# Will this change to a Trainium2 kernel pass its check?

The kernel runs 3 model parts in a row (stable3, qwenmoe, mobilellm) on the 8 cores of one Trainium2 chip. It is written with Tile and Bass and kept as a source tree under src/, which a build step joins into one file. The check builds it, runs it in the instruction-level simulator with the race detector on, and compares the outputs with a reference. The source before the change passes.

## The change

~~~diff
--- a/src/common/arena.py
+++ b/src/common/arena.py
@@ -3,7 +3,7 @@
 from src.common.kit import BF16, F32
 FIXED = {
     "tab32": ([128, WIDTH], F32), "tab16": ([128, WIDTH], BF16), "place": ([128, 4, 96], BF16), "minus_half": ([128, 12], F32),
-    "stat": ([128, 64], F32), "x_all": ([96, 2560], BF16), "vec1": ([128, 2, 20], BF16), "vec1f": ([128, 2, 20], F32),
+    "stat": ([128, 64], F32), "x_all": ([96, 2560], BF16), "vec_in": ([10, 512], BF16), "rows": ([9, 848], BF16), "gates_in": ([96, 3], BF16), "vec1f": ([128, 2, 20], F32),
     "hid1": ([128, 7, 96], BF16), "y0": ([128, 512], BF16), "gain2": ([128, 512], BF16), "gates": ([128, 3, 96], F32),
     "hid2": ([128, 12, 96], BF16), "part_a": ([96, 1152], BF16), "part_o": ([96, 1408], BF16),
     "got_a": ([96, 1152], BF16), "got_o": ([96, 1408], BF16), "y1a": ([96, 384], BF16), "y1b": ([64, 448], BF16), "y0r": ([32, 512], BF16),
@@ -21,11 +21,11 @@
     },
     "high": {
         "got1": (0, [96, 2048], BF16), "h2": (4096, [128, 512], BF16), "h2_all": (5120, [96, 2048], BF16), "ht2": (9216, [128, 16, 96], BF16),
-        "silu2": (12288, [128, 2, 288], F32), "tmp2": (14592, [128, 288], F32), "sq2": (15744, [128, 512], F32), "place32": (17792, [128, 4, 96], F32),
+        "silu2": (12288, [128, 2, 288], F32), "tmp2": (14592, [128, 288], F32), "sq2": (15744, [128, 512], F32), "place32": (17792, [128, 4, 96], F32), "turn_parts": (9216, [128, 2, 128], F32),
         "gotf": (0, [48, 8, 144], BF16), "gq": (5120, [48, 1922], BF16), "out0": (9216, [96, 2560], BF16), "out1": (14336, [96, 2048], BF16),
     },
 }
-RING = 96 * 1024
+RING = 120 * 1024
 def size_of(shape, dtype):
     n = 4 if dtype == F32 else 2
     for d in shape[1:]:
--- a/src/common/consts.py
+++ b/src/common/consts.py
@@ -1,5 +1,4 @@
 import numpy as np
-from src.common.kit import BF16, F32, ds
 WIDTHS = {"ident": 128, "eighth": 96, "same32": 128, "ones": 128, "fold12": 32, "fold6": 128, "spread4": 128,
           "lift": 128, "own6": 6}
 AT, WIDTH = {}, 0
@@ -27,32 +26,8 @@
     for n in range(4):
         cols.append((p // 32 == n) & (r < 12) & (c == 42 + r // 6 * 48 + r % 6))
     return np.ascontiguousarray(np.concatenate(cols, axis=1).astype(np.float32))
-def setup(kit):
-    nc, ins, mem = kit.nc, kit.ins, kit.mem
-    src = kit.table = nc.inline_tensor(table(), name="table")
-    nc.gpsimd.memset(mem["minus_half"][:], -0.5)
-    nc.scalar.dma_start(out=mem["tab32"][:], in_=src[:, 0:WIDTH])
-    for i, name in enumerate(("stable3_g_m", "stable3_b_m")):
-        nc.scalar.dma_start(out=mem["vec1"][:, i, :].rearrange("p (c j) -> p c j", j=4),
-                            in_=ins[name].rearrange("(c p j) -> p c j", p=128, j=4))
-    nc.vector.tensor_copy(out=mem["tab16"][:], in_=mem["tab32"][:])
-    nc.vector.tensor_copy(out=mem["vec1f"][:], in_=mem["vec1"][:])
-    kit.c32 = {n: mem["tab32"][:, a:a + WIDTHS[n]] for n, a in AT.items()}
-    kit.c16 = {n: mem["tab16"][:, a:a + WIDTHS[n]] for n, a in AT.items()}
-def late_setup(kit):
-    nc, ins, mem, bank = kit.nc, kit.ins, kit.mem, kit.mem.bank
-    core = nc.scalar.partition_id()
-    nc.scalar.dma_start(out=mem["place32"][:], in_=kit.table[:, WIDTH:].rearrange("p (n c) -> p n c", n=4)[:, :, ds(42 - core * 6, 96)])
-    nc.gpsimd.tensor_copy(out=mem["place"][:], in_=mem["place32"][:])
-    g = mem["gain2"]
-    with kit.tc.tile_pool(name="late", bufs=1) as pool:
-        raw = pool.tile([4, 512], BF16, name="g2raw")
-        nc.scalar.dma_start(out=raw[:], in_=ins["qwenmoe_g_m"].rearrange("(n f) -> n f", n=4))
-        nc.tensor.matmul(bank[0][:], lhsT=kit.c16["spread4"][:4, :], rhs=raw[:], start=True, stop=True)
-        nc.scalar.copy(out=g[:], in_=bank[0][:])
-        gates = pool.tile([96, 3], BF16, name="gates_in")
-        nc.scalar.dma_start(out=gates[:], in_=ins["qwenmoe_gates"][:, :])
-        for e in range(3):
-            nc.tensor.matmul(bank[1][:, 96 * e:96 * e + 96], lhsT=gates[:, e:e + 1].broadcast_to([96, 128]), rhs=kit.c16["ident"][:96, 0:96], start=True, stop=True)
-        nc.vector.tensor_copy(out=mem["gates"][:].rearrange("p e t -> p (e t)"), in_=bank[1][:, 0:288])
+def embed(kit):
+    kit.table = kit.nc.inline_tensor(table(), name="table")
+    kit.c32 = {n: kit.mem["tab32"][:, a:a + WIDTHS[n]] for n, a in AT.items()}
+    kit.c16 = {n: kit.mem["tab16"][:, a:a + WIDTHS[n]] for n, a in AT.items()}
 
--- a/src/common/exchange.py
+++ b/src/common/exchange.py
@@ -1,7 +1,10 @@
 from src.common.kit import CORES, F32
 ALL = [list(range(CORES))]
+def _open(kit, dst):
+    kit.exchanges = getattr(kit, "exchanges", 0) + 1
+    return kit.tc.collective(replica_groups=ALL, shared_outs=[dst[:]], sems=1, stream=f"x{kit.exchanges}")
 def rows_to_owners(kit, dst, src):
-    with kit.tc.collective(replica_groups=ALL, shared_outs=[dst[:]], sems=1) as cc:
+    with _open(kit, dst) as cc:
         (came,) = cc.sems
         n = 0
         for half in range(2):
@@ -9,7 +12,7 @@
             n += cc.remote_dma_broadcast_einops(dst[rows, :], src[rows, :], remote_sem=came, rearrange="R (S t) n -> S (R t) n", sizes={"t": 6})
         cc.wait_inc(came, n, acquire=[dst[:]])
 def rows_to_all(kit, dst, src, blocks, width, first=0):
-    with kit.tc.collective(replica_groups=ALL, shared_outs=[dst[:]], sems=1) as cc:
+    with _open(kit, dst) as cc:
         (came,) = cc.sems
         n = 0
         for b in range(blocks):
@@ -19,22 +22,22 @@
                                                     remote_sem=came, repeat="R t n -> S (R t) n")
         cc.wait_inc(came, n, acquire=[dst[:]])
 def features_to_owners(kit, dst, src, width):
-    with kit.tc.collective(replica_groups=ALL, shared_outs=[dst[:]], sems=1) as cc:
+    with _open(kit, dst) as cc:
         (came,) = cc.sems
         n = cc.remote_dma_broadcast_einops(dst[:], src[0:48, :], remote_sem=came, rearrange="R q (S n) -> S q R n", sizes={"n": width})
         cc.wait_inc(came, n, acquire=[dst[:]])
 def sequences_to_owners(kit, dst, src):
-    with kit.tc.collective(replica_groups=ALL, shared_outs=[dst[:]], sems=1) as cc:
+    with _open(kit, dst) as cc:
         (came,) = cc.sems
         n = cc.remote_dma_broadcast_einops(dst[:].bitcast(F32), src[:].bitcast(F32), remote_sem=came, rearrange="R (S t) n -> S (R t) n", sizes={"t": 6})
         cc.wait_inc(came, n, acquire=[dst[:]])
 def slots_to_all(kit, dst, src):
-    with kit.tc.collective(replica_groups=ALL, shared_outs=[dst[:]], sems=1) as cc:
+    with _open(kit, dst) as cc:
         (came,) = cc.sems
         n = cc.remote_dma_broadcast_einops(dst[:], src[:], remote_sem=came, repeat="R p f -> S p R f")
         cc.wait_inc(came, n, acquire=[dst[:]])
 def slots_to_owners(kit, dst, src):
-    with kit.tc.collective(replica_groups=ALL, shared_outs=[dst[:]], sems=1) as cc:
+    with _open(kit, dst) as cc:
         (came,) = cc.sems
         n = cc.remote_dma_broadcast_einops(dst[:], src[:], remote_sem=came, rearrange="R p (S f) -> S p R f", sizes={"S": 8})
         cc.wait_inc(came, n, acquire=[dst[:]])
--- /dev/null
+++ b/src/common/vectors.py
@@ -0,0 +1,59 @@
+from src.common.consts import WIDTH
+from src.common.kit import ALU, ds
+from src.common.lines import section
+SPREAD, TURN, GATES = 0, 1, 2
+def load(kit):
+    nc, ins, mem, small = kit.nc, kit.ins, kit.mem, kit.lines["small"]
+    rows = mem["rows"]
+    for dst, src in (
+        (rows[0:4, 0:512], ins["qwenmoe_g_m"].rearrange("(n f) -> n f", n=4)),
+        (rows[0:9, 512:640], ins["mobilellm_g_m"].rearrange("(k p) -> k p", p=128)),
+        (rows[0:1, 640:784], ins["mobilellm_g_a"].rearrange("(o f) -> o f", o=1)),
+        (rows[0:1, 784:816], ins["mobilellm_cos"][:, :]),
+        (rows[0:1, 816:848], ins["mobilellm_sin"][:, :]),
+        (mem["gates_in"][:], ins["qwenmoe_gates"][:, :]),
+    ):
+        small.inc(nc.scalar.dma_start(out=dst, in_=src), 16)
+    core = nc.gpsimd.partition_id()
+    placed = kit.table[:, WIDTH:].rearrange("p (n c) -> p n c", n=4)[:, :, ds(42 - core * 6, 96)]
+    kit.lines["place"].inc(nc.gpsimd.dma_start(out=mem["place32"][:], in_=placed), 16)
+def spread(kit):
+    nc, mem, lines = kit.nc, kit.mem, kit.lines
+    pe, act, dve, pool = (lines[n] for n in ("pe", "act", "dve", "pool"))
+    rows, c16, c32, bank = mem["rows"], kit.c16, kit.c32, mem.bank
+    with section(kit, "vectors") as sec:
+        lines["small"].wait(nc.tensor, lines["small"].total)
+        first = pe.inc(nc.tensor.matmul(bank[SPREAD][:], lhsT=c16["spread4"][:4, :], rhs=rows[0:4, 0:512], start=True, stop=True))
+        one = c16["ident"][0:1, 0:1]
+        nc.tensor.matmul(bank[TURN][:, 64:65], lhsT=rows[0:1, 640:768], rhs=one, start=True, stop=True)
+        nc.tensor.matmul(bank[TURN][:16, 65:66], lhsT=rows[0:1, 768:784], rhs=one, start=True, stop=True)
+        nc.tensor.matmul(bank[TURN][:, 66:75], lhsT=rows[0:9, 512:640], rhs=c16["ident"][:9, 0:9], start=True, stop=True)
+        second = pe.inc(nc.tensor.matmul(bank[TURN][:, 0:64], lhsT=c16["ones"][0:1, :], rhs=rows[0:1, 784:848], start=True, stop=True))
+        for e in range(3):
+            mm = nc.tensor.matmul(bank[GATES][:, 96 * e:96 * e + 96], lhsT=mem["gates_in"][:, e:e + 1].broadcast_to([96, 128]),
+                                  rhs=c16["ident"][:96, 0:96], start=True, stop=True)
+        third = pe.inc(mm)
+        pe.wait(nc.scalar, first)
+        act.inc(nc.scalar.copy(out=mem["gain2"][:], in_=bank[SPREAD][:]))
+        pe.wait(nc.vector, second)
+        parts = mem["turn_parts"]
+        for k, name in enumerate(("ident", "lift")):
+            angle = bank[TURN][:, 32 * k:32 * k + 32].rearrange("p (o f) -> p o f", o=1).broadcast_to([128, 4, 32])
+            made = nc.vector.tensor_tensor(out=parts[:, k].rearrange("p (n f) -> p n f", n=4), in0=c32[name].rearrange("p (n f) -> p n f", n=4),
+                                           in1=angle, op=ALU.mult)
+        made = dve.inc(made)
+        nc.vector.tensor_copy(out=mem["ga"][:, 0:1], in_=bank[TURN][:, 64:65])
+        nc.vector.tensor_copy(out=mem["ga"][:16, 1:2], in_=bank[TURN][:16, 65:66])
+        nc.vector.tensor_copy(out=mem["gm"][:], in_=bank[TURN][:, 66:75])
+        dve.wait(nc.vector, made)
+        dve.inc(nc.vector.tensor_tensor(out=mem["turn"][:], in0=parts[:, 0], in1=parts[:, 1], op=ALU.add))
+        pe.wait(nc.scalar, third)
+        act.inc(nc.scalar.copy(out=mem["gates"][:].rearrange("p e t -> p (e t)"), in_=bank[GATES][:, 0:288]))
+        lines["place"].wait(nc.scalar, 16)
+        act.inc(nc.scalar.copy(out=mem["place"][:], in_=mem["place32"][:]))
+        for line in (act, dve):
+            for name in ("rows", "gates_in", "gain2", "turn", "turn_parts", "ga", "gm", "gates", "place", "place32", "tab16", "tab32"):
+                sec.ends(line, line.total, mem[name])
+            for b in (SPREAD, TURN, GATES):
+                sec.ends(line, line.total, bank[b])
+
--- a/src/mobilellm/setup.py
+++ /dev/null
@@ -1,28 +0,0 @@
-from src.common.kit import ALU, BF16, F32
-def run(kit):
-    nc, ins, mem, bank = kit.nc, kit.ins, kit.mem, kit.mem.bank
-    nc.gpsimd.memset(mem["sparse"][:], 0.0)
-    nc.gpsimd.memset(mem["kt"][:], 0.0)
-    with kit.tc.tile_pool(name="mo_setup", bufs=1) as pool:
-        ones = pool.tile([1, 128], BF16, name="ones_row")
-        nc.vector.memset(ones[:], 1.0)
-        both = pool.tile([1, 64], BF16, name="angles")
-        nc.scalar.dma_start(out=both[:, 0:32], in_=ins["mobilellm_cos"][:, :])
-        nc.scalar.dma_start(out=both[:, 32:64], in_=ins["mobilellm_sin"][:, :])
-        nc.tensor.matmul(bank[7][:, 0:64], lhsT=ones[:], rhs=both[:], start=True, stop=True)
-        a = pool.tile([128, 2, 128], F32, name="turn_parts")
-        for k, name in enumerate(("ident", "lift")):
-            angle = bank[7][:, 32 * k:32 * k + 32].rearrange("p (o f) -> p o f", o=1).broadcast_to([128, 4, 32])
-            nc.vector.tensor_tensor(out=a[:, k].rearrange("p (n f) -> p n f", n=4), in0=kit.c32[name].rearrange("p (n f) -> p n f", n=4), in1=angle,
-                                    op=ALU.mult)
-        nc.vector.tensor_tensor(out=mem["turn"][:], in0=a[:, 0], in1=a[:, 1], op=ALU.add)
-        low = pool.tile([128, 2], BF16, name="ga_in")
-        nc.scalar.dma_start(out=low[:, 0:1], in_=ins["mobilellm_g_a"][0:128].rearrange("(p o) -> p o", o=1))
-        nc.scalar.dma_start(out=low[:16, 1:2], in_=ins["mobilellm_g_a"][128:144].rearrange("(p o) -> p o", o=1))
-        nc.vector.tensor_copy(out=mem["ga"][:, 0:1], in_=low[:, 0:1])
-        nc.vector.tensor_copy(out=mem["ga"][:16, 1:2], in_=low[:16, 1:2])
-        rows = pool.tile([9, 128], BF16, name="gm_in")
-        nc.scalar.dma_start(out=rows[:], in_=ins["mobilellm_g_m"].rearrange("(k p) -> k p", p=128))
-        nc.tensor.matmul(bank[7][:, 128:137], lhsT=rows[:], rhs=kit.c16["ident"][:9, 0:9], start=True, stop=True)
-        nc.vector.tensor_copy(out=mem["gm"][:], in_=bank[7][:, 128:137])
-
--- a/src/qwenmoe/layer.py
+++ b/src/qwenmoe/layer.py
@@ -5,6 +5,8 @@
     mem, lines = kit.mem, kit.lines
     with section(kit, "qwenmoe") as sec:
         kit.stream.issue(upto)
+        kit.lines["pool"].inc(kit.nc.gpsimd.memset(mem["sparse"][:], 0.0))
+        kit.lines["pool"].inc(kit.nc.gpsimd.memset(mem["kt"][:], 0.0))
         ready = flip.run(kit)
         down.seed(kit, DOWN_A, A)
         read, hid = [(0, lines["dve"].entry)] * 2, [lines["dve"].entry]
@@ -19,6 +21,8 @@
         done = down.matmuls(kit, "a", DOWN_A, A, hid[1:])
         counts = down.store(kit, "a", DOWN_A, A, done, mem["part_a"], 0)
         kit.stream.name_tensors(sec, "qw_gate00", upto)
+        for name in ("sparse", "kt"):
+            sec.ends(lines["pool"], lines["pool"].total, mem[name])
         for line, count in counts.items():
             for name in ("h2_all", "ht2", "silu2", "tmp2", "hid2", "gates", "part_a", "place", "y0", "tab16"):
                 sec.ends(line, count, mem[name])
--- a/src/schedule.py
+++ b/src/schedule.py
@@ -1,11 +1,10 @@
-from src.common import consts, exchange, outputs
+from src.common import consts, exchange, outputs, vectors
 from src.common.arena import Arena
 from src.common.kit import Kit
 from src.common.lines import Line
 from src.common.stream import Stream
 from src.mobilellm import attend, finish, keys, mlp, out, project, residual
 from src.mobilellm import config as mobilellm_config
-from src.mobilellm import setup as mobilellm_setup
 from src.qwenmoe import config as qwenmoe_config
 from src.qwenmoe import head
 from src.qwenmoe import layer as qwenmoe
@@ -21,16 +20,15 @@
     kit = Kit(tc, ins, outs)
     nc = kit.nc
     mem = kit.mem = Arena(nc)
-    kit.lines = {name: Line(tc, name) for name in ("xin", "pe", "act", "dve", "pool")}
+    kit.lines = {name: Line(tc, name) for name in ("xin", "tab", "vin", "small", "place", "pe", "act", "dve", "pool")}
     with mem.stack:
         kit.stream = Stream(kit, loads(ins))
-        consts.setup(kit)
+        consts.embed(kit)
         stable3.run(kit, "qw_up01")
         exchange.rows_to_owners(kit, mem["got1"], mem["part1"])
-        consts.late_setup(kit)
+        vectors.spread(kit)
         head.run(kit)
         exchange.rows_to_all(kit, mem["h2_all"], mem["h2"], 4, 512)
-        mobilellm_setup.run(kit)
         qwenmoe.run(kit, "mo_down")
         exchange.features_to_owners(kit, mem["gotf"], mem["part_a"], mobilellm_config.MINE)
         exchange.rows_to_owners(kit, mem["got_a"], mem["part_a"])
--- a/src/stable3/config.py
+++ b/src/stable3/config.py
@@ -5,6 +5,7 @@
 HID = [128] * 6 + [96]
 GATE, UP = (0, 1), (2, 3)
 FLIP = (4, 5, 6, 7)
+VEC = 0
 DOWN = (4, 5, 6, 7)
 MAIN = 2048
 PER_LOAD = 2
--- a/src/stable3/layer.py
+++ b/src/stable3/layer.py
@@ -1,24 +1,35 @@
+from src.common import vectors
+from src.common.consts import WIDTH
 from src.common.lines import section
 from src.stable3 import down, gate_up, norm
 def run(kit, upto):
     nc, mem, lines = kit.nc, kit.mem, kit.lines
     with section(kit, "stable3") as sec:
         kit.x_ready = lines["xin"].inc(nc.sync.dma_start(out=mem["x_all"][:], in_=kit.ins["stable3_x"][:, :]), 16)
+        lines["tab"].inc(nc.sync.dma_start(out=mem["tab32"][:], in_=kit.table[:, 0:WIDTH]), 16)
+        for i, name in enumerate(("stable3_g_m", "stable3_b_m")):
+            src = kit.ins[name].rearrange("(c f) -> c f", c=5)
+            lines["vin"].inc(nc.scalar.dma_start(out=mem["vec_in"][5 * i:5 * i + 5, :], in_=src), 16)
+        vectors.load(kit)
+        pool = lines["pool"]
+        pool.wait(nc.gpsimd, pool.inc(nc.gpsimd.memset(mem["minus_half"][:], -0.5)))
         kit.stream.issue("st_down3")
         std = norm.stats(kit)
-        ready = norm.flip(kit, std)
+        vec = norm.gains(kit)
+        ready = norm.flip(kit, std, vec)
         up_done = gate_up.matmuls(kit, ready)
         down.seed(kit)
         hid = gate_up.hidden(kit, up_done)
         done = down.matmuls(kit, hid)
         down.store(kit, done)
-        first, last = "st_gate0", "st_down3"
         kit.stream.issue(upto)
-        kit.stream.name_tensors(sec, first, upto)
-        for name in ("x_all", "stat", "z1", "ht1", "silu1", "hid1", "part1", "tab16", "vec1f", "minus_half"):
-            for line in ("act", "dve", "freed"):
-                sec.ends(lines[line], kit.stream.count_of(last) if line == "freed" else lines[line].total, mem[name])
-        for b in range(8):
-            for line in ("act", "dve"):
-                sec.ends(lines[line], lines[line].total, mem.bank[b])
+        kit.stream.name_tensors(sec, "st_gate0", upto)
+        for line in (lines["act"], lines["dve"]):
+            for name in ("x_all", "stat", "z1", "ht1", "silu1", "hid1", "part1", "tab16", "tab32", "vec_in", "vec1f", "minus_half"):
+                sec.ends(line, line.total, mem[name])
+            for b in range(8):
+                sec.ends(line, line.total, mem.bank[b])
+        for name in ("rows", "gates_in"):
+            sec.ends(lines["small"], lines["small"].total, mem[name])
+        sec.ends(lines["place"], 16, mem["place32"])
 
--- a/src/stable3/norm.py
+++ b/src/stable3/norm.py
@@ -1,5 +1,19 @@
 from src.common.kit import ACT, ALU, BF16
-from src.stable3.config import CHUNKS, FLIP, J
+from src.stable3.config import CHUNKS, FLIP, J, VEC
+def gains(kit):
+    nc, mem = kit.nc, kit.mem
+    pe, act, dve = kit.lines["pe"], kit.lines["act"], kit.lines["dve"]
+    kit.lines["tab"].wait(nc.scalar, 16)
+    kit.lines["vin"].wait(nc.tensor, 32)
+    act.wait(nc.tensor, act.inc(nc.scalar.copy(out=mem["tab16"][:], in_=mem["tab32"][:])))
+    ps = mem.bank[VEC][:].bitcast(BF16)
+    for j in range(J):
+        op = nc.tensor.transpose(ps[:, 10 * j:10 * j + 10], mem["vec_in"][:, j:512:J], kit.c16["ident"][:10, 0:10])
+    pe.wait(nc.scalar, pe.inc(op))
+    for v in range(2):
+        src = ps[:, 0:40].rearrange("p (j v c) -> p v c j", j=J, v=2)[:, v]
+        op = nc.scalar.copy(out=mem["vec1f"][:, v, :].rearrange("p (c j) -> p c j", j=J), in_=src)
+    return act.inc(op)
 def stats(kit):
     nc, dve, pool = kit.nc, kit.lines["dve"], kit.lines["pool"]
     x, st = kit.mem["x_all"], kit.mem["stat"]
@@ -13,7 +27,7 @@
     var = dve.inc(nc.vector.tensor_scalar(out=st[:96, 34:35], in0=st[:96, 33:34], scalar1=1e-6, scalar2=None, op0=ALU.add))
     dve.wait(nc.gpsimd, var)
     return pool.inc(nc.gpsimd.tensor_tensor(out=st[:96, 1:2], in0=st[:96, 34:35], in1=kit.mem["minus_half"][:96, 0:1], op=ALU.pow))
-def flip(kit, std):
+def flip(kit, std, vec_ready):
     nc, mem = kit.nc, kit.mem
     pe, dve, act = kit.lines["pe"], kit.lines["dve"], kit.lines["act"]
     x, z, st, ht, vec = mem["x_all"], mem["z1"], mem["stat"], mem["ht1"], mem["vec1f"]
@@ -31,6 +45,8 @@
         flipped = pe.inc(op)
         eng, line = ((nc.vector, dve), (nc.scalar, act))[c % 2]
         pe.wait(eng, flipped)
+        if c < 2:
+            act.wait(eng, vec_ready)
         for j in range(J):
             k = J * c + j
             src = ps[:, 96 * j:96 * j + 96]
~~~

## Review

The change adds raw-counted lines, a vectors section, an overlay tile turn_parts at high offset 9216 and a larger RING. Where does the arena place "high", "low" and fixed tiles and the ring, and how are the bytes counted?

~~~text
$ cat -n src/common/arena.py | sed -n '1,54p'
1	from contextlib import ExitStack
2	from src.common.consts import WIDTH
3	from src.common.kit import BF16, F32
4	FIXED = {
5	    "tab32": ([128, WIDTH], F32), "tab16": ([128, WIDTH], BF16), "place": ([128, 4, 96], BF16), "minus_half": ([128, 12], F32),
6	    "stat": ([128, 64], F32), "x_all": ([96, 2560], BF16), "vec1": ([128, 2, 20], BF16), "vec1f": ([128, 2, 20], F32),
7	    "hid1": ([128, 7, 96], BF16), "y0": ([128, 512], BF16), "gain2": ([128, 512], BF16), "gates": ([128, 3, 96], F32),
8	    "hid2": ([128, 12, 96], BF16), "part_a": ([96, 1152], BF16), "part_o": ([96, 1408], BF16),
9	    "got_a": ([96, 1152], BF16), "got_o": ([96, 1408], BF16), "y1a": ([96, 384], BF16), "y1b": ([64, 448], BF16), "y0r": ([32, 512], BF16),
10	    "xt": ([128, 2, 48], BF16), "xg": ([128, 2, 48], BF16), "sq3": ([128, 2, 48], F32), "ga": ([128, 2], F32), "turn": ([128, 128], BF16),
11	    "gm": ([128, 9], F32), "qk": ([128, 384], BF16), "v_new": ([32, 384], BF16), "qt": ([128, 3, 4, 6], BF16),
12	    "p": ([108, 193], F32), "pb": ([108, 193], BF16), "pt": ([96, 2, 108], BF16), "dg": ([108, 108], BF16), "pn": ([6, 108], BF16),
13	    "mt": ([128, 9, 6], BF16), "xt_own": ([128, 54], BF16), "x2": ([128, 54], F32), "sq4": ([128, 54], F32), "xg4": ([128, 54], F32),
14	    "r4": ([128, 6], F32), "h4": ([128, 54], BF16), "h4_all": ([128, 8, 54], BF16), "silu4": ([128, 144], F32), "hid4": ([128, 3, 48], BF16),
15	    "part4": ([128, 432], BF16), "got4": ([128, 8, 54], BF16), "y2t": ([128, 54], BF16), "y2": ([54, 128], BF16), "out2": ([54, 8, 128], BF16),
16	}
17	ZONES = {
18	    "low": {
19	        "z1": (0, [96, 2560], BF16), "ht1": (5120, [128, 20, 96], BF16), "silu1": (8960, [128, 672], F32), "part1": (11648, [96, 2048], BF16),
20	        "kt": (0, [128, 18, 194], BF16), "sparse": (7008, [128, 18 * 134], BF16), "pq": (11840, [48, 1922], BF16),
21	    },
22	    "high": {
23	        "got1": (0, [96, 2048], BF16), "h2": (4096, [128, 512], BF16), "h2_all": (5120, [96, 2048], BF16), "ht2": (9216, [128, 16, 96], BF16),
24	        "silu2": (12288, [128, 2, 288], F32), "tmp2": (14592, [128, 288], F32), "sq2": (15744, [128, 512], F32), "place32": (17792, [128, 4, 96], F32),
25	        "gotf": (0, [48, 8, 144], BF16), "gq": (5120, [48, 1922], BF16), "out0": (9216, [96, 2560], BF16), "out1": (14336, [96, 2048], BF16),
26	    },
27	}
28	RING = 96 * 1024
29	def size_of(shape, dtype):
30	    n = 4 if dtype == F32 else 2
31	    for d in shape[1:]:
32	        n *= d
33	    return -(-n // 32) * 32
34	class Arena:
35	    def __init__(self, nc):
36	        self.nc, self.stack, self.t = nc, ExitStack(), {}
37	        self.start = -(-nc.sbuf_base // 32) * 32
38	        at = 0
39	        for name, (shape, dtype) in FIXED.items():
40	            self.put(name, shape, dtype, at)
41	            at += size_of(shape, dtype)
42	        for uses in ZONES.values():
43	            for name, (offset, shape, dtype) in uses.items():
44	                self.put(name, shape, dtype, at + offset)
45	            at += max(offset + size_of(shape, dtype) for offset, shape, dtype in uses.values())
46	        self.ring_at = at
47	        self.total = at + RING
48	        self.fence = self.stack.enter_context(nc.sbuf_tensor("arena", [128, self.total // 2], BF16))
49	        self.bank = [self.stack.enter_context(nc.psum_tensor(f"bank{i}", [128, 512], F32)) for i in range(8)]
50	    def put(self, name, shape, dtype, at):
51	        self.t[name] = self.nc.alloc_sbuf_tensor_at(name, shape, dtype, offset=self.start + at)
52	        return self.t[name]
53	    def __getitem__(self, name):
54	        return self.t[name]
~~~

Arena places tiles at start plus at, and ring_at plus RING gives total; the low zone ends at 11648+4096=15744 and the high zone at 17792+1536=19328. What do Line.inc, Line.wait, Line.entry and section do in src/common/lines.py?

~~~text
$ cat -n src/common/lines.py | sed -n '1,28p'
1	from contextlib import contextmanager
2	class Line:
3	    def __init__(self, tc, name):
4	        self.sem = tc.alloc_semaphore(name)
5	        self.name = name
6	        self.total = 0
7	        self.entry = 0
8	    def inc(self, inst, n=1):
9	        inst.then_inc(self.sem, n)
10	        self.total += n
11	        return self.total
12	    def wait(self, engine, count):
13	        engine.wait_ge(self.sem, count - self.entry)
14	class Section:
15	    def __init__(self):
16	        self.done = {}
17	    def ends(self, line, count, *tensors):
18	        self.done.setdefault((line.sem, count - line.entry), []).extend(t[:] for t in tensors)
19	@contextmanager
20	def section(kit, name):
21	    for line in kit.lines.values():
22	        line.entry = line.total
23	    sec = Section()
24	    with kit.tc.tile_critical(name=name, done=sec.done):
25	        yield sec
26	        for line in kit.lines.values():
27	            if line.total > line.entry:
28	                sec.done.setdefault((line.sem, line.total - line.entry), [])
~~~

Line.wait uses count minus entry, and section resets entry and hands done to tile_critical. Which limits for SBUF do the docs state?

~~~text
$ grep -rnE '19[0-9] ?KiB|192 ?K|208 ?K|24 ?MiB|usable_end|196608|212992|SBUF.{0,40}(KiB|KB|MiB|bytes per partition)' docs
(library or docs, not printed)
~~~

The docs give about 208 KiB usable (docs/trainium-docs/memories/01-sbuf.md line 22, table near line 285). What order do stream loads follow on which queue, and what does name_tensors add in src/common/stream.py?

~~~text
$ cat -n src/common/stream.py | sed -n '1,66p'
1	from dataclasses import dataclass, field
2	from src.common.arena import RING, size_of
3	from src.common.kit import BF16
4	from src.common.lines import Line
5	SEMS = 16
6	@dataclass
7	class Load:
8	    name: str
9	    shape: list
10	    pieces: object
11	    tensor: object = None
12	    ready: int = 0
13	    line: object = None
14	    after: int = -1
15	    dmas: list = field(default_factory=list)
16	class Stream:
17	    def __init__(self, kit, loads):
18	        self.kit, self.loads, self.issued, self.released = kit, loads, 0, 0
19	        self.by_name = {ld.name: ld for ld in loads}
20	        self.lines = [Line(kit.tc, f"load{i}") for i in range(SEMS)]
21	        for line in self.lines:
22	            kit.lines[line.name] = line
23	        self.freed = kit.lines["freed"] = Line(kit.tc, "freed")
24	        self.plan()
25	    def plan(self):
26	        at, spans = 0, []
27	        for i, ld in enumerate(self.loads):
28	            n = size_of(ld.shape, BF16)
29	            if at + n > RING:
30	                at = 0
31	            ld.tensor = self.kit.mem.put(f"w{i}", ld.shape, BF16, self.kit.mem.ring_at + at)
32	            over = [k for k, (a, b) in enumerate(spans) if a < at + n and at < b]
33	            ld.after = max([i - SEMS] + over)
34	            spans.append((at, at + n))
35	            at += n
36	        for i in range(1, len(self.loads)):
37	            self.loads[i].after = max(self.loads[i].after, self.loads[i - 1].after)
38	    def issue(self, upto):
39	        sync = self.kit.nc.sync
40	        last = self.loads.index(self.by_name[upto])
41	        while self.issued <= last:
42	            ld = self.loads[self.issued]
43	            line = ld.line = self.lines[self.issued % SEMS]
44	            if ld.after >= 0:
45	                self.freed.wait(sync, ld.after + 1)
46	            for dst, src in ld.pieces(ld.tensor):
47	                ld.ready = line.inc(sync.dma_start(out=dst, in_=src), 16)
48	            self.issued += 1
49	    def wait(self, engine, name):
50	        ld = self.by_name[name]
51	        ld.line.wait(engine, ld.ready)
52	        return ld.tensor
53	    def free(self, inst, name):
54	        assert self.loads[self.released].name == name, (name, self.loads[self.released].name)
55	        self.released += 1
56	        self.freed.inc(inst)
57	    def count_of(self, name):
58	        return self.loads.index(self.by_name[name]) + 1
59	    def name_tensors(self, sec, first, last):
60	        a, b = (self.loads.index(self.by_name[n]) for n in (first, last))
61	        for i in range(a, b + 1):
62	            ld = self.loads[i]
63	            if i < self.released:
64	                sec.ends(self.freed, i + 1, ld.tensor)
65	            elif i < self.issued:
66	                sec.ends(ld.line, ld.ready, ld.tensor)
~~~

In what order does src/schedule.py run the stages and the loads, and which stages come after qwenmoe.run?

~~~text
$ cat -n src/schedule.py | sed -n '1,59p'
1	from src.common import consts, exchange, outputs
2	from src.common.arena import Arena
3	from src.common.kit import Kit
4	from src.common.lines import Line
5	from src.common.stream import Stream
6	from src.mobilellm import attend, finish, keys, mlp, out, project, residual
7	from src.mobilellm import config as mobilellm_config
8	from src.mobilellm import setup as mobilellm_setup
9	from src.qwenmoe import config as qwenmoe_config
10	from src.qwenmoe import head
11	from src.qwenmoe import layer as qwenmoe
12	from src.stable3 import config as stable3_config
13	from src.stable3 import layer as stable3
14	from src.stable3 import rest as stable3_rest
15	def loads(ins):
16	    return (stable3_config.loads(ins) + qwenmoe_config.loads_in(ins) + qwenmoe_config.loads_down(ins, "a", qwenmoe_config.A)
17	            + mobilellm_config.loads_project(ins) + mobilellm_config.loads_past(ins, "k") + mobilellm_config.loads_past(ins, "v")
18	            + mobilellm_config.loads_out(ins) + qwenmoe_config.loads_down(ins, "b", qwenmoe_config.B) + stable3_rest.loads(ins)
19	            + mobilellm_config.loads_mlp(ins))
20	def run(tc, ins, outs):
21	    kit = Kit(tc, ins, outs)
22	    nc = kit.nc
23	    mem = kit.mem = Arena(nc)
24	    kit.lines = {name: Line(tc, name) for name in ("xin", "pe", "act", "dve", "pool")}
25	    with mem.stack:
26	        kit.stream = Stream(kit, loads(ins))
27	        consts.setup(kit)
28	        stable3.run(kit, "qw_up01")
29	        exchange.rows_to_owners(kit, mem["got1"], mem["part1"])
30	        consts.late_setup(kit)
31	        head.run(kit)
32	        exchange.rows_to_all(kit, mem["h2_all"], mem["h2"], 4, 512)
33	        mobilellm_setup.run(kit)
34	        qwenmoe.run(kit, "mo_down")
35	        exchange.features_to_owners(kit, mem["gotf"], mem["part_a"], mobilellm_config.MINE)
36	        exchange.rows_to_owners(kit, mem["got_a"], mem["part_a"])
37	        project.run(kit)
38	        exchange.sequences_to_owners(kit, mem["gq"], mem["pq"])
39	        keys.run(kit)
40	        outputs.rows_a(kit)
41	        residual.run(kit)
42	        attend.run(kit)
43	        out.run(kit)
44	        exchange.slots_to_all(kit, mem["h4_all"], mem["h4"])
45	        qwenmoe.rest(kit)
46	        stable3_rest.run(kit)
47	        exchange.rows_to_owners(kit, mem["got_o"], mem["part_o"])
48	        mlp.run(kit)
49	        exchange.slots_to_owners(kit, mem["got4"], mem["part4"])
50	        outputs.rows_rest(kit)
51	        finish.run(kit)
52	        exchange.slots_to_all(kit, mem["out2"], mem["y2"])
53	        exchange.rows_to_all(kit, mem["out0"], mem["y0"], 4, 512)
54	        exchange.rows_to_all(kit, mem["out0"], mem["y0r"], 1, 512, 2048)
55	        exchange.rows_to_all(kit, mem["out1"], mem["y1a"], 3, 384)
56	        exchange.rows_to_all(kit, mem["out1"], mem["y1b"], 2, 448, 1152)
57	        nc.sync.dma_start(out=outs[2].rearrange("(r t) (k p) -> (t k) r p", t=6, p=128), in_=mem["out2"][:])
58	        nc.sync.dma_start(out=outs[0][:, :], in_=mem["out0"][:])
59	        nc.sync.dma_start(out=outs[1][:, :], in_=mem["out1"][:])
~~~

The hazards now named: SBUF total with RING 122880, waits on small and place whose passed values reduce to zero, sparse over part1, kt over z1 and ht1, turn_parts over ht2. What is the exact usable size per partition after the reserve, in the size table of docs/trainium-docs/memories/01-sbuf.md near line 285?

~~~text
$ cat -n docs/trainium-docs/memories/01-sbuf.md | sed -n '276,300p'
(library or docs, not printed)
~~~

Usable space is 229376 minus 16384 minus about 129 bytes by that table; mem["sparse"] and mem["kt"] are written at src/mobilellm/setup.py lines 4-5 before, and in the qwenmoe section after. Which docs lines describe tile_critical, its done and its boundary waits?

~~~text
$ grep -rnE 'tile_critical|done=' docs
(library or docs, not printed)
~~~

What does src/stable3/gate_up.py do with banks, freed loads and the act and dve lines after the flip, including the bank that VEC names?

~~~text
$ cat -n src/stable3/gate_up.py | sed -n '1,44p'
1	from src.common.kit import ACT, ALU
2	from src.stable3.config import CHUNKS, GATE, HID, J, TILES, UP
3	def spot(mem, banks, m):
4	    return mem.bank[banks[m // 4]][:HID[m], 96 * (m % 4):96 * (m % 4) + 96]
5	def matmuls(kit, ht_ready):
6	    nc, mem, pe, stream = kit.nc, kit.mem, kit.lines["pe"], kit.stream
7	    up_done = []
8	    for c in range(CHUNKS):
9	        for name, banks in (("gate", GATE), ("up", UP)):
10	            load = f"st_{name}{c}"
11	            w = stream.wait(nc.tensor, load)
12	            if name == "gate":
13	                line, count = ht_ready[c]
14	                line.wait(nc.tensor, count)
15	            last = c == CHUNKS - 1
16	            pairs = [(j, m) for m in range(7) for j in range(J)] if last else [(j, m) for j in range(J) for m in range(7)]
17	            for i, (j, m) in enumerate(pairs):
18	                k = J * c + j
19	                at = 864 * j + 128 * m
20	                mm = nc.tensor.matmul(spot(mem, banks, m), lhsT=w[:, at:at + HID[m]], rhs=mem["ht1"][:, k, :],
21	                                      start=k == 0 and m % 4 == 0, stop=k == TILES - 1, skip_group_check=True)
22	                if i == len(pairs) - 1:
23	                    stream.free(mm, load)
24	                elif last and name == "up" and j == J - 1:
25	                    up_done.append(pe.inc(mm))
26	    return up_done
27	def hidden(kit, up_done):
28	    nc, mem = kit.nc, kit.mem
29	    act, dve, pe, freed = kit.lines["act"], kit.lines["dve"], kit.lines["pe"], kit.lines["freed"]
30	    s, hid = mem["silu1"], mem["hid1"]
31	    freed.wait(nc.scalar, kit.stream.count_of("st_gate4"))
32	    out = []
33	    for rows, tiles in ((128, (0, 4)), (128, (4, 6)), (96, (6, 7))):
34	        a, b = tiles
35	        bank, cols = a // 4, slice(96 * (a % 4), 96 * (a % 4) + 96 * (b - a))
36	        silu = act.inc(nc.scalar.activation(out=s[:rows, 96 * a:96 * b], in_=mem.bank[GATE[bank]][:rows, cols], func=ACT.Silu))
37	        act.wait(nc.vector, silu)
38	        if b == 4:
39	            pe.wait(nc.vector, up_done[3])
40	        else:
41	            freed.wait(nc.vector, kit.stream.count_of("st_up4"))
42	        dst = hid[:rows, a:b, :].rearrange("p m t -> p (m t)")
43	        out.append(dve.inc(nc.vector.tensor_tensor(out=dst, in0=s[:rows, 96 * a:96 * b], in1=mem.bank[UP[bank]][:rows, cols], op=ALU.mult)))
44	    return [out[0]] * 4 + [out[1]] * 2 + [out[2]]
~~~

The grep pointed to docs/trainium-docs/programming-models/02-tile.md, among others to lines 118 to 160. VEC bank 0 is also GATE bank 0, but the gate matmul waits on ready[0], whose DVE op would wait on vec_ready. What does a section with done wait for at entry, and for tensors placed by address?

~~~text
$ cat -n docs/trainium-docs/programming-models/02-tile.md | sed -n '116,168p'
(library or docs, not printed)
~~~

stream.py places each load under a name of its own and lets loads share bytes once the ring wraps, so ring layout weighs. Which loads, in which shapes, does src/mobilellm/config.py declare?

~~~text
$ cat -n src/mobilellm/config.py | sed -n '1,36p'
1	from src.common.stream import Load
2	D, MINE = 1152, 144
3	SEQ, GROUPS, HEADS, E = 6, 6, 3, 64
4	PAIRS = SEQ * GROUPS // 2
5	PITCH = 134
6	KEYS = 193
7	NEW = 96
8	TILES = 9
9	HID = 3
10	ROWS_MINE = [(0, 128), (128, 16)]
11	PROJECT = (0, 1, 2, 3, 4)
12	XT, SQ = 7, 6
13	KEY_FLIP = (5, 6)
14	def loads_project(ins):
15	    def pieces(t):
16	        out = []
17	        for i, (first, rows) in enumerate(ROWS_MINE):
18	            at = 0
19	            for name, width in (("q", D), ("k", 384), ("v", 384)):
20	                out.append((t[:rows, i, at:at + width], ins[f"mobilellm_w_{name}"][first:first + rows, :]))
21	                at += width
22	        return out
23	    return [Load("mo_qkv", [128, 2, 1920], pieces)]
24	def loads_past(ins, name):
25	    src = ins[f"mobilellm_{name}_past"].rearrange("b g (p h) e -> p (b g) (h e)", h=2)
26	    return [Load(f"mo_{name}", [96, 36, 128], lambda t: [(t[:], src)])]
27	def loads_out(ins):
28	    src = ins["mobilellm_w_o"].rearrange("(m g h e) n -> m g e h n", m=3, g=2, h=3)
29	    return [Load(f"mo_o{m}", [128, 3, D], lambda t, m=m: [(t[64 * g:64 * g + 64], src[m, g]) for g in range(2)]) for m in range(3)]
30	def loads_mlp(ins):
31	    out = []
32	    for name in ("gate", "up"):
33	        src = ins[f"mobilellm_w_{name}"].rearrange("(k p) n -> p k n", p=128)
34	        out.append(Load(f"mo_{name}", [128, TILES, 384], lambda t, src=src: [(t[:], src)]))
35	    wd = ins["mobilellm_w_down"].rearrange("(k p) n -> p k n", p=128)
36	    return out + [Load("mo_down", [128, HID, D], lambda t: [(t[:], wd)])]
~~~

Which loads, in which shapes, does src/qwenmoe/config.py declare, in the order of src/schedule.py lines 15-19?

~~~text
$ cat -n src/qwenmoe/config.py | sed -n '1,32p'
1	from src.common.stream import Load
2	D, F = 2048, 352
3	EXPERTS = 4
4	J = 4
5	TILES = 16
6	HID = [128, 128, 96]
7	FLIP = (2, 3)
8	GATE, UP = (0, 2), (1, 3)
9	HALVES = 2
10	A = [(0, 384), (384, 384), (768, 384)]
11	B = [(1152, 448), (1600, 448)]
12	DOWN_A, DOWN_B = (4, 5, 6), (5, 6)
13	def matrix(ins, name, e):
14	    return ins[f"qwenmoe_w_{name}"][e] if e < 3 else ins[f"qwenmoe_w_s{name[0]}"]
15	def loads_in(ins):
16	    out = []
17	    for e in range(EXPERTS):
18	        for name in ("gate", "up"):
19	            w = matrix(ins, name, e).rearrange("(c p j) n -> p c (j n)", p=128, j=J)
20	            for h in range(HALVES):
21	                src = w[:, 2 * h:2 * h + 2]
22	                out.append(Load(f"qw_{name}{e}{h}", [128, 2, J * F], lambda t, src=src: [(t[:], src)]))
23	    return out
24	def loads_down(ins, part, cols):
25	    first, end = cols[0][0], cols[-1][0] + cols[-1][1]
26	    out = []
27	    for e in range(EXPERTS):
28	        w = matrix(ins, "down", e)[:, first:end]
29	        main, tail = w[0:256].rearrange("(k p) n -> p k n", p=128), w[256:352]
30	        out.append(Load(f"qw_down_{part}{e}", [128, 3, end - first],
31	                        lambda t, main=main, tail=tail: [(t[:, 0:2, :], main), (t[:96, 2, :], tail)]))
32	    return out
~~~

The sync waits stay on earlier loads. What loads and waits does src/stable3/rest.py add?

~~~text
$ cat -n src/stable3/rest.py | sed -n '1,24p'
1	from src.common.lines import section
2	from src.common.stream import Load
3	from src.stable3.config import HID, MAIN
4	BANK = 4
5	def loads(ins):
6	    wd = ins["stable3_w_down"]
7	    src = wd[0:768, MAIN:].rearrange("(k p) n -> p k n", p=128)
8	    return [Load("st_rest", [128, 7, 512], lambda t: [(t[:, 0:6, :], src), (t[:96, 6, :], wd[768:864, MAIN:])])]
9	def run(kit):
10	    nc, mem, lines = kit.nc, kit.mem, kit.lines
11	    dve, freed, stream = lines["dve"], lines["freed"], kit.stream
12	    with section(kit, "st_rest") as sec:
13	        w = stream.wait(nc.tensor, "st_rest")
14	        ps = mem.bank[BANK][:96, :]
15	        nc.tensor.matmul(ps, lhsT=kit.c16["eighth"][:96, 0:96], rhs=mem["x_all"][:, MAIN:], start=True, stop=False)
16	        for i in range(7):
17	            mm = nc.tensor.matmul(ps, lhsT=mem["hid1"][:HID[i], i, :], rhs=w[:HID[i], i, :], start=False, stop=i == 6)
18	        stream.free(mm, "st_rest")
19	        freed.wait(nc.vector, stream.count_of("st_rest"))
20	        done = dve.inc(nc.vector.tensor_copy(out=mem["part_o"][:, 0:512], in_=ps))
21	        stream.name_tensors(sec, "st_rest", "st_rest")
22	        for name in ("x_all", "hid1", "tab16", "part_o"):
23	            sec.ends(dve, done, mem[name])
24	        sec.ends(dve, done, mem.bank[BANK])
~~~

src/stable3/rest.py has one load of 7168 bytes. The spare semaphores for the new streams were not counted and stay open. Does the changed kernel pass?

## Verdict

1. The change moves constant setup into raw sections, enlarges RING to 122880 and gives each exchange a stream.
2. Tile ordered the setup before. In vectors.spread the values that Line.wait passes for small and place reduce to zero, since section resets entry (lines.py 21-22), and Tile adds the count at entry (02-tile.md line 157); stable3 lists rows, gates_in and place32 in done, and 02-tile.md line 153 makes the readers wait. Closed.
3. Bank VEC=0 is also a GATE bank: gate matmuls wait for ready[0] (gate_up.py 12-14), whose DVE op follows the wait for vec_ready. Closed.
4. sparse (7008+4824=11832) overlaps part1 (11648); Tile orders aliases at section edges (02-tile.md line 154). turn_parts at 9216 overlaps ht2 and out0, and is listed. Closed.
5. Ring: the shapes of the stable3 loads are not printed, so the positions are not derived; likely no load waits for a release in a later section. This weighs most, as a deadlock; it likely does not fire.
6. Memory: fixed tiles 46240, zones 15744+19328, ring 122880 give 204192, under about 212863; sbuf_base was not read and the margin is 8671. Likely fits.
7. Streams: exhaustion of semaphores stays open and is weighed as unlikely.

Forecast: passes.

## The check

~~~text
tile_stack_stable3_qwenmoe_mobilellm.py: 31 modules, 1245 lines
Relative error of output 0 in the simulator: 3.066e-03
Relative error of output 1 in the simulator: 4.716e-03
Relative error of output 2 in the simulator: 6.282e-03
1 passed
~~~

## What the pass rests on

The check passed, so no hazard named in the review fired. The wait in norm.flip on vec_ready guards the DVE reads of vec1f and, through ready[0], the gate matmul writes of bank 0. Which lines hold it, and what else in gains and flip orders DVE after the ACT copies?

~~~text
$ cat -n src/stable3/norm.py | sed -n '1,59p'
1	from src.common.kit import ACT, ALU, BF16
2	from src.stable3.config import CHUNKS, FLIP, J, VEC
3	def gains(kit):
4	    nc, mem = kit.nc, kit.mem
5	    pe, act, dve = kit.lines["pe"], kit.lines["act"], kit.lines["dve"]
6	    kit.lines["tab"].wait(nc.scalar, 16)
7	    kit.lines["vin"].wait(nc.tensor, 32)
8	    act.wait(nc.tensor, act.inc(nc.scalar.copy(out=mem["tab16"][:], in_=mem["tab32"][:])))
9	    ps = mem.bank[VEC][:].bitcast(BF16)
10	    for j in range(J):
11	        op = nc.tensor.transpose(ps[:, 10 * j:10 * j + 10], mem["vec_in"][:, j:512:J], kit.c16["ident"][:10, 0:10])
12	    pe.wait(nc.scalar, pe.inc(op))
13	    for v in range(2):
14	        src = ps[:, 0:40].rearrange("p (j v c) -> p v c j", j=J, v=2)[:, v]
15	        op = nc.scalar.copy(out=mem["vec1f"][:, v, :].rearrange("p (c j) -> p c j", j=J), in_=src)
16	    return act.inc(op)
17	def stats(kit):
18	    nc, dve, pool = kit.nc, kit.lines["dve"], kit.lines["pool"]
19	    x, st = kit.mem["x_all"], kit.mem["stat"]
20	    kit.lines["xin"].wait(nc.vector, kit.x_ready)
21	    for c in range(CHUNKS):
22	        last = nc.vector.bn_stats(out=st[:96, 2 + 6 * c:8 + 6 * c], in_=x[:, 512 * c:512 * c + 512])
23	    dve.wait(nc.vector, dve.inc(last))
24	    done = dve.inc(nc.vector.bn_aggr(out=st[:96, 32:34], in_=st[:96, 2:32]))
25	    dve.wait(nc.vector, done)
26	    nc.vector.tensor_scalar(out=st[:96, 0:1], in0=st[:96, 32:33], scalar1=0.0, scalar2=None, op0=ALU.add)
27	    var = dve.inc(nc.vector.tensor_scalar(out=st[:96, 34:35], in0=st[:96, 33:34], scalar1=1e-6, scalar2=None, op0=ALU.add))
28	    dve.wait(nc.gpsimd, var)
29	    return pool.inc(nc.gpsimd.tensor_tensor(out=st[:96, 1:2], in0=st[:96, 34:35], in1=kit.mem["minus_half"][:96, 0:1], op=ALU.pow))
30	def flip(kit, std, vec_ready):
31	    nc, mem = kit.nc, kit.mem
32	    pe, dve, act = kit.lines["pe"], kit.lines["dve"], kit.lines["act"]
33	    x, z, st, ht, vec = mem["x_all"], mem["z1"], mem["stat"], mem["ht1"], mem["vec1f"]
34	    ready = []
35	    kit.lines["pool"].wait(nc.vector, std)
36	    zs = [dve.inc(nc.vector.tensor_scalar(out=z[:, 512 * c:512 * c + 512], in0=x[:, 512 * c:512 * c + 512], scalar1=st[:96, 0:1],
37	                                          scalar2=st[:96, 1:2], op0=ALU.subtract, op1=ALU.mult)) for c in range(CHUNKS)]
38	    for c in range(CHUNKS):
39	        ps = mem.bank[FLIP[c % 4]][:].bitcast(BF16)
40	        dve.wait(nc.tensor, zs[c])
41	        if c == 4:
42	            ready[0][0].wait(nc.tensor, ready[0][1])
43	        for j in range(J):
44	            op = nc.tensor.transpose(ps[:, 96 * j:96 * j + 96], z[:, 512 * c + j:512 * c + 512:J], kit.c16["ident"][:96, 0:96])
45	        flipped = pe.inc(op)
46	        eng, line = ((nc.vector, dve), (nc.scalar, act))[c % 2]
47	        pe.wait(eng, flipped)
48	        if c < 2:
49	            act.wait(eng, vec_ready)
50	        for j in range(J):
51	            k = J * c + j
52	            src = ps[:, 96 * j:96 * j + 96]
53	            if line is dve:
54	                op = nc.vector.tensor_scalar(out=ht[:, k, :], in0=src, scalar1=vec[:, 0, k:k + 1], scalar2=vec[:, 1, k:k + 1],
55	                                             op0=ALU.mult, op1=ALU.add)
56	            else:
57	                op = nc.scalar.activation(out=ht[:, k, :], in_=src, func=ACT.Identity, scale=vec[:, 0, k:k + 1], bias=vec[:, 1, k:k + 1])
58	        ready.append((line, line.inc(op)))
59	    return ready
~~~

Which library lines describe how the race detector treats two accesses on different engines without a semaphore between them?

~~~text
$ grep -rnE 'RaceCondition|race detector' docs/trainium-docs/programming-models
(library or docs, not printed)
~~~

Lines 47-49 of src/stable3/norm.py hold the wait; in lines 3-59 the other DVE waits are on pool std, on dve counts, on xin and on PE flips, and none of these follows the ACT copies of lines 13-15. The docs grep named no race rule. How does the check end when c == 1 alone keeps the wait?

In norm.flip, act.wait(eng, vec_ready) at lines 48-49 of src/stable3/norm.py is the link from the ACT copies that fill vec1f (lines 13-15) to the DVE reads of vec1f for c equal to 0, 2 and 4. It also makes ready[0] imply that ACT has read bank 0, before the first gate matmul writes there. With the wait kept for c equal to 1 alone, DVE follows PE and not ACT, so the race detector should report vec1f, or the gate matmul on bank 0.

~~~diff
--- a/src/stable3/norm.py
+++ b/src/stable3/norm.py
@@ -45,7 +45,7 @@
         flipped = pe.inc(op)
         eng, line = ((nc.vector, dve), (nc.scalar, act))[c % 2]
         pe.wait(eng, flipped)
-        if c < 2:
+        if c == 1:
             act.wait(eng, vec_ready)
         for j in range(J):
             k = J * c + j
~~~

Likely a data race: a RaceCondition between the ACT copy that writes vec1f and the DVE tensor_scalar of the flip that reads it; less likely the read check reports vec1f uninitialized first.

~~~text
tile_stack_stable3_qwenmoe_mobilellm.py: 31 modules, 1245 lines
E   concourse.bass_interp.WorkerRaceCondition: Worker process crashed during simulation: 1 (exit code 1), 2 (exit code 1), 3 (exit code 1), 4 (exit code 1), 6 (exit code 1), 7 (exit code 1), 8 (exit code 1)
E   Worker 1 raised bass_rust.RaceCondition: Single-core race (core 0)
E   READ(timed_kernel/vec1f_103) without proper synchronization with prior op WRITE(timed_kernel/vec1f_103) which is Activation instruction #10, but this READ is only synchronized with Activation instructions through #9.
E   Prior Instruction I-266 : ACT TensorCopy wait:S[pe]>=1 out=[dt.float32@timed_kernel/vec1f_103_set:[[40, 128], [1, 20]]] in=[dt.bfloat16@bank0_set:[[1024, 128], [1, 5], [10, 4]]]  layer=timed_kernel
E   Current Instruction I-280 : DVE TensorScalarPtr wait:S[pe]>=2 out=[dt.bfloat16@timed_kernel/ht1_146_set:[[1920, 128], [1, 96]]] in=[dt.bfloat16@bank4_set:[[1024, 128], [1, 96]], dt.float32@timed_kernel/vec1f_103_set:[[40, 128], [1, 1]], dt.float32@timed_kernel/vec1f_103_set+20:[[40, 128], [1, 1]]] op0=AluOpType.mult reverse0=False op1=AluOpType.add reverse1=False apply_transpose=False is_tensor_scalar_addr=False is_scalar_tensor_tensor=False is_tensor_tensor_scan=False negate_second_output=False  layer=timed_kernel
E   Prior WRITE AP: PhysicalAccessPattern(ap=[[40, 128], [1, 20]], offset=0, dtype=dt.float32, dynamic_ap_info=None, memref='timed_kernel/vec1f_103', memsetref='timed_kernel/vec1f_103_set', shape_register=None, bass_ap=None)
E   Current READ AP: PhysicalAccessPattern(ap=[[40, 128], [1, 1]], offset=0, dtype=dt.float32, dynamic_ap_info=None, memref='timed_kernel/vec1f_103', memsetref='timed_kernel/vec1f_103_set', shape_register=None, bass_ap=None)
E   Shadow view of prior WRITE:37
E   Shadow view of current READ:95
E   Prior Instruction Traceback:
E     File "test_sim_stack_stable3_qwenmoe_mobilellm.py", line 1161, in test_tile_stack_stable3_qwenmoe_mobilellm
E       _rtest()
E     File "test_sim_stack_stable3_qwenmoe_mobilellm.py", line 867, in test_tile_stack_stable3_qwenmoe_mobilellm
E       _ret = tile_stack_stable3_qwenmoe_mobilellm_kernel(tc, ins, outs)
E     File "src/main.py:6, in tile_stack_stable3_qwenmoe_mobilellm_kernel
E       schedule__run(tc, ins, outs)
E     File "src/schedule.py:27, in schedule__run
E       stable3_layer__run(kit, "qw_up01")
E     File "src/stable3/layer.py:18, in stable3_layer__run
E       vec = stable3_norm__gains(kit)
E     File "src/stable3/norm.py:15, in stable3_norm__gains
E       op = nc.scalar.copy(out=mem["vec1f"][:, v, :].rearrange("p (c j) -> p c j", j=stable3_config__J), in_=src)
E   Current Instruction Traceback:
E     File "test_sim_stack_stable3_qwenmoe_mobilellm.py", line 1161, in test_tile_stack_stable3_qwenmoe_mobilellm
E       _rtest()
E     File "test_sim_stack_stable3_qwenmoe_mobilellm.py", line 867, in test_tile_stack_stable3_qwenmoe_mobilellm
E       _ret = tile_stack_stable3_qwenmoe_mobilellm_kernel(tc, ins, outs)
E     File "src/main.py:6, in tile_stack_stable3_qwenmoe_mobilellm_kernel
E       schedule__run(tc, ins, outs)
E     File "src/schedule.py:27, in schedule__run
E       stable3_layer__run(kit, "qw_up01")
E     File "src/stable3/layer.py:19, in stable3_layer__run
E       ready = stable3_norm__flip(kit, std, vec)
E     File "src/stable3/norm.py:54, in stable3_norm__flip
E       op = nc.vector.tensor_scalar(out=ht[:, k, :], in0=src, scalar1=vec[:, 0, k:k + 1], scalar2=vec[:, 1, k:k + 1],
E   caused by RuntimeError: in instruction I-280: OpDebugInfo(OpDebugInfoData { op_name: None, tensorizer_id: None, filename: Some("tile_stack_stable3_qwenmoe_mobilellm.py"), lineno: Some(1115), bass_funcname: Some("stable3_norm__flip"), kernel_name: Some("test_tile_stack_stable3_qwenmoe_mobilellm:timed_kernel"), 
E   (The other workers' errors are in this exception's `raised`, and on stderr.)
1 failed
~~~

## Why

In the changed kernel the ACT copies in norm.gains fill vec1f inside the stable3 section, and norm.flip makes the first DVE and ACT readers wait for that count on the act semaphore; this version passed. With the wait kept for c equal to 1 alone, the race detector reported a RaceCondition: the DVE read of vec1f at src/stable3/norm.py line 54 waited for pe>=2 and was synchronized with ACT instructions only through #9, while the write was #10. The runs do not isolate RING, the exchange streams, the done entries, the moved memsets or the same wait's cover for bank 0. In these runs, DVE reads of vec1f held where they were ordered after its writes, and failed where the DVE wait reached PE's transposes but not ACT's copies.

Read before the verdict: src/common/arena.py:1-54, src/common/lines.py:1-28, src/common/stream.py:1-66, src/schedule.py:1-59, docs/trainium-docs/memories/01-sbuf.md:276-300, src/stable3/gate_up.py:1-44, docs/trainium-docs/programming-models/02-tile.md:116-168, src/mobilellm/config.py:1-36, src/qwenmoe/config.py:1-32, src/stable3/rest.py:1-24.
